# Will this change to a Trainium2 kernel pass its check?

The kernel runs 3 model parts in a row (gemma, jetmoe, whisper) on the 8 cores of one Trainium2 chip. It is written with Tile and Bass and kept as a source tree under src/, which a build step joins into one file. The check builds it, runs it in the instruction-level simulator with the race detector on, and compares the outputs with a reference. The source before the change passes.

## The change

~~~diff
--- a/src/common/plan.py
+++ b/src/common/plan.py
@@ -132,7 +132,7 @@
         "self_pT": 6,
         "self_mix": 5,
         "memT": (0, 1),
-        "kv_beside_sums": (4, 1),
+        "kv_beside_sums": (1, 4),
         "kv": (2, 3, 4),
         "kv_last": (6, 7),
         "columns": (5, 6),
--- a/src/whisper/order.py
+++ b/src/whisper/order.py
@@ -28,16 +28,15 @@
 def first_keys(k, banks):
     k.kv_banks, k.psum = "kv_beside_sums", borrowed(banks)
     k.bg = Background(k, kv_units(k), reads)
-    k.bg.run("T00 T01 k_bias K00 T10 T11 K01 K10 K11")
+    k.bg.run("T00 T01 k_bias T10 T11")
     k.bg.settle()
     k.psum = k.map.bank
 def first_norm(k, meanwhile):
     ln1_normalize(k)
-    k.bg.run("T20 T21")
+    k.bg.run("K00 K01 T20 T21")
     k.bg.settle()
-    k.warm(2, 4)
     ln1_transpose(k)
-    k.bg.run("K20 K21")
+    k.bg.run("K10 K11")
     k.bg.settle()
     out = residual_columns(k)
     project_qkv(k, 0)
@@ -54,35 +53,34 @@
     self_scores(k, 0)
     self_scores(k, 1)
     evacuate_v(k)
-    run("T30 T31 M0")
-    k.warm(1, 0)
+    run("K20 K21 T30")
+    k.warm(1, 1)
     self_softmax(k, 0)
     self_softmax(k, 1)
     self_mix_transpose(k, (0, 1))
-    k.warm(1, 0)
+    k.warm(1, 1)
     self_mix_o(k)
     gather_mix_o(k)
-    run("K30")
+    run("M0")
     self_transposes_c(k)
+    run("T31")
+    self_scores(k, 2)
     run("T40")
-    self_scores(k, 2)
-    run("T41")
     self_softmax(k, 2)
-    run("K31 T50")
+    run("K30 T41")
     self_mix_transpose(k, (2,))
     k.warm(1, 4)
     self_mix_c(k)
     gather_mix_c(k)
     row_tables(k)
     clear_middle_head(k)
-    run("T51 M2 K40")
-    k.bg.settle()
-    swap_k(k, 0, 4)
+    run("K31 T50 K40")
 def first_residual(k):
     run = k.bg.run
-    run("own K41")
+    run("own M2 T51")
+    swap_k(k, 0, 4)
     k.res1 = residual(k, "residual", k.xb, 4, 0, "res1")
-    o_projection(k, lambda: run("K50"), lambda: run("K51"))
+    o_projection(k, lambda: run("K41 K50"), lambda: run("K51"))
 def queries(k):
     bg = k.bg
     bg.run("norms M4 v_bias")
@@ -106,13 +104,13 @@
     swap_v(k, f, f + 1)
 def scores(k):
     cross_scores(k, 0)
-    cross_qc_tile(k)
     cross_softmax(k, 0)
     value(k, 2)
+    value(k, 3)
+    cross_qc_tile(k)
     cross_scores(k, 1)
     cross_softmax(k, 1)
     k.nc.scalar.preload_act_table_set("gelu_apprx_tanh_and_others")
-    value(k, 3)
     value(k, 4, load=False)
     cross_norm(k, 0)
     value(k, 5, load=False)
~~~

## Review

The diff reorders calls in src/whisper/order.py: K00 and K01 move behind ln1_normalize, the settle before swap_k(k, 0, 4) goes, and cross_qc_tile moves behind value(k, 3). This look reads that file before the change: what do first_keys, first_norm, the middle and scores run, and in what order?

~~~text
$ cat -n src/whisper/order.py | sed -n '1,80p'
1	from src.common.order import Background, look_back
2	from src.common.spread import feature_columns
3	from src.common.types import P
4	from src.whisper.columns import co_projection, o_projection, residual
5	from src.whisper.config import NK
6	from src.whisper.cross_attn import (
7	    cross_mix, cross_norm, cross_out, cross_q, cross_q_tiles, cross_qc_tile, cross_scores, cross_softmax,
8	    cross_spread, cross_transpose, fold_cq, spread_cq, swap_cq,
9	)
10	from src.whisper.cross_kv import borrowed, kv_units, reads, swap_k, swap_v
11	from src.whisper.layer_norm import ln1_normalize, ln1_transpose
12	from src.whisper.loads import late_loads
13	from src.whisper.mlp import (
14	    down, exchange_partials, final_residual, fold_up, gather_output, mlp, reduce_columns, store,
15	)
16	from src.whisper.prologue import clear_middle_head, constants, core_registers, qkv_bias, residual_columns, row_tables
17	from src.whisper.self_attn import (
18	    evacuate_qk, evacuate_v, gather_mix_c, gather_mix_o, project_qkv, self_mix_c, self_mix_o, self_mix_transpose,
19	    self_scores, self_softmax, self_transposes, self_transposes_c, swap_c,
20	)
21	def before_x(k):
22	    k.nc.scalar.preload_act_table_set("natural_log_exp_and_others")
23	    constants(k)
24	    core_registers(k)
25	def spread_vectors(k):
26	    feature_columns(k, k.rowsA, k.lnA, k.map.bank("ln_rows", [P, NK, 2]))()
27	    qkv_bias(k)
28	def first_keys(k, banks):
29	    k.kv_banks, k.psum = "kv_beside_sums", borrowed(banks)
30	    k.bg = Background(k, kv_units(k), reads)
31	    k.bg.run("T00 T01 k_bias K00 T10 T11 K01 K10 K11")
32	    k.bg.settle()
33	    k.psum = k.map.bank
34	def first_norm(k, meanwhile):
35	    ln1_normalize(k)
36	    k.bg.run("T20 T21")
37	    k.bg.settle()
38	    k.warm(2, 4)
39	    ln1_transpose(k)
40	    k.bg.run("K20 K21")
41	    k.bg.settle()
42	    out = residual_columns(k)
43	    project_qkv(k, 0)
44	    project_qkv(k, 1)
45	    out()
46	    evacuate_qk(k)
47	    swap_c(k)
48	    project_qkv(k, 2)
49	    meanwhile()
50	    k.kv_banks = "kv"
51	def self_attention(k):
52	    run, k.bg.loads = k.bg.run, late_loads(k)
53	    self_transposes(k)
54	    self_scores(k, 0)
55	    self_scores(k, 1)
56	    evacuate_v(k)
57	    run("T30 T31 M0")
58	    k.warm(1, 0)
59	    self_softmax(k, 0)
60	    self_softmax(k, 1)
61	    self_mix_transpose(k, (0, 1))
62	    k.warm(1, 0)
63	    self_mix_o(k)
64	    gather_mix_o(k)
65	    run("K30")
66	    self_transposes_c(k)
67	    run("T40")
68	    self_scores(k, 2)
69	    run("T41")
70	    self_softmax(k, 2)
71	    run("K31 T50")
72	    self_mix_transpose(k, (2,))
73	    k.warm(1, 4)
74	    self_mix_c(k)
75	    gather_mix_c(k)
76	    row_tables(k)
77	    clear_middle_head(k)
78	    run("T51 M2 K40")
79	    k.bg.settle()
80	    swap_k(k, 0, 4)
~~~

It showed that first_keys sets k.psum to borrowed(banks) and sets it to k.map.bank at line 33, with K00 to K11 between; the change moves those K units past line 33. Line 10 imports borrowed, kv_units, reads and swap_k from src/whisper/cross_kv.py. Which psum function, banks and tiles do the T and K units use there, and what does reads say?

~~~text
$ cat -n src/whisper/cross_kv.py | sed -n '1,80p'
1	from itertools import count
2	from src.common.matmul import accumulate, affine, copy, turn
3	from src.common.types import ACT, ALU, BF16, DVE, F32, P, ts
4	from src.whisper.config import HF, NF, NK
5	from src.whisper.prologue import vector_units
6	def borrowed(tiles):
7	    def place(what, shape, dtype, turn):
8	        bank, (p, *dims) = tiles[turn % len(tiles)][:], shape
9	        bank = bank if dtype == F32 else bank.bitcast(dtype)
10	        if len(dims) == 1:
11	            return bank[0:p, 0 : dims[0]]
12	        return bank[0:p, 0 : dims[0] * dims[1]].rearrange("p (a c) -> p a c", a=dims[0])
13	    return place
14	def transpose(k, f, half):
15	    def unit():
16	        pt = k.psum("memT", [P, 5, P], BF16, half)
17	        k.last = turn(k.nc, k.const.ident, [(pt[:, a, :], k.mem[f][:, 5 * half + a :: NK]) for a in range(5)])
18	        dst = k.memT[:, 5 * half : 5 * half + 5, ts(f, P)]
19	        return lambda: copy(k.nc, (DVE, ACT)[half], dst, pt[:])
20	    return unit
21	def k_heads(k, f, n, bank):
22	    cell = {}
23	    dst, bias = k.kn[:, HF * n + 128 * f : HF * n + 128 * f + 128], k.b_ckf[:, n : n + 1]
24	    cols = slice(192 * n, 192 * n + 128)
25	    def multiply(half):
26	        pairs = [(k.w_ck[half][:, a, cols], k.memT[:, 5 * half + a, ts(f, P)]) for a in range(5)]
27	        k.last = accumulate(k.nc, cell["ps"][:], pairs, first=half == 0, last=half == 1)
28	    def first():
29	        cell["ps"] = bank([P, P])
30	        multiply(0)
31	    def second():
32	        multiply(1)
33	        ps = cell["ps"]
34	        if n == 0:
35	            return lambda: k.nc.vector.tensor_scalar(out=dst, in0=ps[:], scalar1=bias, scalar2=None, op0=ALU.add)
36	        return lambda: affine(k.nc, ACT, dst, ps[:], 1.0, bias)
37	    def whole():
38	        first()
39	        return second()
40	    return first, second, whole
41	def k_middle(k, f, bank):
42	    def unit():
43	        ps = bank([P, P])
44	        for a in range(NK):
45	            for b in range(2):
46	                k.nc.tensor.matmul(
47	                    ps[64 * b : 64 * b + 64, :], lhsT=k.w_ck[a // 5][:, a % 5, 128:192],
48	                    rhs=k.memT[:, a, ts(f + b, P)], start=a == 0, stop=a == NK - 1,
49	                )
50	        def out():
51	            for b in range(2):
52	                half = slice(64 * b, 64 * b + 64)
53	                affine(k.nc, ACT, k.kco[0:64, ts(f + b, P)], ps[half, :], 1.0, k.b_ckf[half, 2:3])
54	        return out
55	    return unit
56	def v_frames(k, f, bank):
57	    cell = {}
58	    def pairs(half):
59	        return [(k.memT[:, 5 * half + a, ts(f, P)], k.w_cv[half][:, a, :]) for a in range(5)]
60	    def first():
61	        cell["ps"] = bank([P, 320])
62	        k.last = accumulate(k.nc, cell["ps"][:], pairs(0), last=False)
63	    def second():
64	        ps = cell["ps"]
65	        k.last = accumulate(k.nc, ps[:], pairs(1), first=False)
66	        return lambda: k.nc.vector.tensor_tensor(out=k.vn[:, f, :], in0=ps[:], in1=k.b_cvb[:], op=ALU.add)
67	    return first, second
68	def reads(name, pending):
69	    return pending[0] == "T" and name[0] != "T" and pending[1] == name[1]
70	def kv_units(k):
71	    turns = count()
72	    def bank(shape):
73	        return k.psum(k.kv_banks, shape, F32, next(turns))
74	    units = vector_units(k, bank)
75	    for f in range(NF):
76	        v = v_frames(k, f, bank)
77	        for n in range(2):
78	            units[f"T{f}{n}"] = transpose(k, f, n)
79	            for part, unit in zip(("a", "b", ""), k_heads(k, f, n, bank)):
80	                units[f"K{f}{n}{part}"] = unit
~~~

K00 to K11 each take their bank by next(turns) from k.psum(k.kv_banks) (lines 71 to 73), and memT uses turn = half (line 16); so K00 to K11, once moved, draw kv_beside_sums from k.map.bank, in the same turns as before, since their order stays and T units take none. The file goes on at line 81: what do the M and V units, swap_k and swap_v write?

~~~text
$ cat -n src/whisper/cross_kv.py | sed -n '81,140p'
81	            units[f"V{f}{n}"] = v[n]
82	        if f % 2 == 0:
83	            units[f"M{f}"] = k_middle(k, f, bank)
84	    return units
85	def swap_k(k, lo, hi):
86	    at = slice(128 * lo, 128 * hi)
87	    def moves(par):
88	        other = (1 - par) * HF
89	        return [
90	            (1, [(k.kx[:, at], k.kn[:, other + 128 * lo : other + 128 * hi]), (k.kcr[0:64, at], k.kco[0:64, at])])
91	        ]
92	    k.ex.swap(moves).wait()
93	def swap_v(k, lo, hi):
94	    tiles = range(lo, hi)
95	    def moves(par):
96	        own, other = (0, 192) if par == 0 else (192, 0)
97	        to_sibling = [(k.vr[:, f, 0:128], k.vn[:, f, other : other + 128]) for f in tiles]
98	        to_sibling += [(k.vr[:, f, 128:192], k.vn[:, f, 128:192]) for f in tiles]
99	        return [(1, to_sibling), (0, [(k.vo[:, f, :], k.vn[:, f, own : own + 128]) for f in tiles])]
100	    k.ex.swap(moves).wait()
~~~

Background, imported at src/whisper/order.py line 1 from src/common/order.py, runs every unit name moved in the diff, and settle is dropped before swap_k. When does run emit an output copy that a unit returns, what does reads force out, and what does settle flush?

~~~text
$ cat -n src/common/order.py | sed -n '1,75p'
1	from concourse import mybir
2	from src.common.types import P
3	def run(steps, count=None):
4	    while count is None or count > 0:
5	        try:
6	            next(steps)
7	        except StopIteration:
8	            return
9	        if count is not None:
10	            count -= 1
11	def start_after(tc, what, earlier, reason="keep bulk loads out of the exchange's way"):
12	    data = mybir.DependencyInfo(mybir.DependencyClass.Sync, mybir.DependencyReason.DATA)
13	    tc.add_manual_dep(what, earlier.ins.name, data, reason=reason)
14	def ignore(tc, later, earlier, reason):
15	    for one in earlier:
16	        tc.declare_no_dep(later.ins, one.ins, reason=reason)
17	def look_back(nc, tiles):
18	    nc.sync.keepalive_nop([nc.sync.lower_ap(tile[:]) for tile in tiles])
19	WIDTH = 512
20	def make_zeros(k, region):
21	    zeros = k.map.tile(region, "zeros", [P, WIDTH])
22	    k.nc.vector.memset(zeros[:], 0.0)
23	    return zeros
24	class Warm:
25	    def __init__(self, k, zeros, place=None):
26	        self.k, self.zeros = k, zeros
27	        self.place = place or (lambda bank: k.map.bank(bank, [P, WIDTH]))
28	    def __call__(self, count, bank):
29	        out, zeros = self.place(bank), self.zeros
30	        for _ in range(count):
31	            self.k.nc.tensor.matmul(out[:], zeros[:, 0:P], zeros[:], start=True, stop=True)
32	class Background:
33	    def __init__(self, k, units, needs):
34	        self.k, self.units, self.needs = k, units, needs
35	        self.evacuate, self.pending = None, ""
36	        self.loads = []
37	    def run(self, names, load=True):
38	        for name in names.split():
39	            assert not self.pending or not self.needs(name, self.pending), (name, self.pending)
40	            after = self.units.pop(name)()
41	            self.settle()
42	            self.evacuate, self.pending = after, name
43	            if self.loads and load:
44	                self.k.stream.behind([self.loads.pop(0)], self.k.last)
45	    def settle(self):
46	        if self.evacuate:
47	            self.evacuate()
48	        self.evacuate, self.pending = None, ""
~~~

The diff swaps kv_beside_sums to (1, 4) in src/common/plan.py beside memT (0, 1). Which banks do the other names of that table use, and does the map give tiles by bank with a release that waits for the former user?

~~~text
$ cat -n src/common/plan.py | sed -n '95,174p'
95	        "row_x": 7,
96	        "row_z": 0,
97	        "sum_y": 0,
98	        "sum_x": 6,
99	        "sum_z": 0,
100	        "x1T": 0,
101	        "r2": 6,
102	        "w_gate": (4, 2),
103	        "w_up": (5, 3),
104	        "w_gate_section": (0, 2, 4),
105	        "w_up_section": (1, 3, 5),
106	        "y2": (6, 7),
107	    },
108	    "jetmoe": {
109	        "route": 5,
110	        "weigh": 4,
111	        "all": tuple(range(N_BANKS)),
112	        "x_turned": (6, 0),
113	        "shared": (0, 0, 6, 0),
114	        "shared_turned": (6, 7),
115	        "shared_rows": (6, 7),
116	        "gathered": (1, 2, 3, 4, 5, 7),
117	        "dense": (1, 2, 3, 6),
118	        "cut": ({"vector": 0, "scalar": 1}, {"vector": 2, "scalar": 3}, {"vector": 4}, {"scalar": 5}),
119	        "turned": ((6, 7), (6, 7), (6, 7), (6, 7)),
120	        "sums": ({"vector": 0, "scalar": 1}, {"vector": 2, "scalar": 3}, {"vector": 2}, {"scalar": 3}),
121	    },
122	    "whisper": {
123	        "ln_rows": 5,
124	        "b_qkv": 4,
125	        "hT": (7, 5),
126	        "x_own": 4,
127	        "qk": 6,
128	        "v": 7,
129	        "qkT": 5,
130	        "qkcT": 7,
131	        "self_scores": (6, 5, 7),
132	        "self_pT": 6,
133	        "self_mix": 5,
134	        "memT": (0, 1),
135	        "kv_beside_sums": (4, 1),
136	        "kv": (2, 3, 4),
137	        "kv_last": (6, 7),
138	        "columns": (5, 6),
139	        "gram": 7,
140	        "cq_rows": 0,
141	        "cq_gb": 5,
142	        "cq": 7,
143	        "cqT": 7,
144	        "cqcT": 5,
145	        "cross_scores": (0, 3),
146	        "cross_pT": (0, 1, 3, 4),
147	        "norm": 0,
148	        "cross_mix": (2, 5),
149	        "upgb": 4,
150	        "x2T": 7,
151	        "up": (0, 1, 2, 3, 4),
152	        "spread3": 6,
153	        "down": (7, 5, 0),
154	        "reduce": 4,
155	    },
156	}
~~~

Background.run emits the new unit, then the former unit's copy (lines 40 to 41), and a T copy stays pending; in the new order K31 and M2 are flushed by T50 and T51 before swap_k(k, 0, 4). Lines 43 to 44 tie late loads to k.last. Who calls first_keys and with what banks, and where are late_loads, vector_units and the map's bank function defined?

~~~text
$ grep -rnE 'first_keys|first_norm|first_residual|def late_loads|def vector_units|def bank|def behind|def preload|kv_banks|def swap\(|kv_last|"memT"|def ln1_|def cross_qc_tile|def cross_softmax|def cross_scores|def residual|def value|banks\b.*=' src
src/jetmoe/dispatch.py:17:    bank = k.bank[k.map.banks("x_turned")[(b, h) == (TB - 1, 1)]]
src/jetmoe/shared.py:45:    banks = k.map.banks("shared_rows")
src/whisper/cross_attn.py:39:def cross_qc_tile(k):
src/whisper/cross_attn.py:43:def cross_scores(k, j):
src/whisper/cross_attn.py:55:def cross_softmax(k, j):
src/whisper/cross_kv.py:16:        pt = k.psum("memT", [P, 5, P], BF16, half)
src/whisper/cross_kv.py:72:    def bank(shape):
src/whisper/cross_kv.py:73:        return k.psum(k.kv_banks, shape, F32, next(turns))
src/whisper/prologue.py:48:def residual_columns(k):
src/whisper/prologue.py:52:def vector_units(k, bank):
src/whisper/order.py:28:def first_keys(k, banks):
src/whisper/order.py:29:    k.kv_banks, k.psum = "kv_beside_sums", borrowed(banks)
src/whisper/order.py:34:def first_norm(k, meanwhile):
src/whisper/order.py:50:    k.kv_banks = "kv"
src/whisper/order.py:81:def first_residual(k):
src/whisper/order.py:101:    k.kv_banks = "kv_last"
src/whisper/order.py:103:def value(k, f, load=True):
src/whisper/plan.py:38:    k.memT = k.map.tile("memT", "memT", [P, NK, HF])
src/whisper/plan.py:39:    k.kn = k.map.tile("memT", "kn", [P, 2 * HF])
src/whisper/columns.py:5:def residual(k, region, res, bias, gain, name, more=None):
src/whisper/loads.py:30:def late_loads(k):
src/whisper/layer_norm.py:6:def ln1_normalize(k):
src/whisper/layer_norm.py:19:def ln1_transpose(k):
src/schedule.py:21:    before_x, first_keys, first_norm, first_residual, mix, mlp_half as whisper_mlp, queries, scores, second_residual,
src/schedule.py:98:    first_keys(w, [j.bank[b] for b in j.map.banks("turned")[0]])
src/schedule.py:111:    first_norm(w, lambda: last_sums(j))
src/schedule.py:115:    first_residual(w)
src/gemma/oproj.py:21:def residual(k, t):
src/common/arena.py:33:    def bank(self, layer, bank, shape, dtype, name):
src/common/arena.py:47:    def banks(self, what):
src/common/arena.py:49:    def bank(self, what, shape, dtype=F32, turn=0):
src/common/stream.py:61:    def behind(self, pieces, earlier):
src/common/plan.py:71:    "memT": _on("slot3", 0, 18432),
src/common/plan.py:134:        "memT": (0, 1),
src/common/plan.py:137:        "kv_last": (6, 7),
src/common/steps.py:12:    def behind(*waits):
src/common/exchange.py:69:    def swap(self, moves):
~~~

The unit names k_bias, own and norms in the diff come from vector_units, imported from src/whisper/prologue.py at src/whisper/cross_kv.py line 5. Which of these take a turn of the bank, what does k_bias write, and what do residual_columns and row_tables use?

~~~text
$ cat -n src/whisper/prologue.py | sed -n '20,99p'
20	    nc.vector.memset(k.second[:, 1:2], 1.0)
21	    nc.vector.memset(k.eps[:], EPS)
22	    for t in (k.QA, k.QB, k.QC):
23	        nc.vector.memset(t[:], 0.0)
24	    with nc.allow_low_precision("sums of one 1 and zeros"):
25	        by_row = k.const.ident[:].rearrange("p (r s) -> p s r", s=16)
26	        nc.vector.tensor_reduce(out=k.every16[:], in_=by_row, axis=AX, op=ALU.add)
27	def clear_middle_head(k):
28	    for t in (k.kco, k.kcr):
29	        k.nc.gpsimd.memset(t[64:128, :], 0.0)
30	def row_tables(k):
31	    nc = k.nc
32	    nc.gpsimd.memset(k.sel[:], 1.0)
33	    nc.gpsimd.memset(k.tok[:], 0.0)
34	    nc.gpsimd.memset(k.tokC[:], 0.0)
35	    for j, n in enumerate((NA, NB)):
36	        select(nc, k.sel[:, j, 0:64], ALU.is_ge, 0.0, n - 1, -1, 0)
37	        select(nc, k.sel[:, j, 64:128], ALU.is_ge, 0.0, -n, 1, 0)
38	        cols = k.tok[:, j, 0:NA] if j == 0 else k.tok[:, j, NA:T]
39	        select(nc, cols, ALU.not_equal, 1.0, 0, 1, -1)
40	        select(nc, cols, ALU.not_equal, 1.0, -n, 1, -1)
41	    select(nc, k.tokC[:], ALU.not_equal, 1.0, -2 * NB, 1, -1)
42	def qkv_bias(k):
43	    ps = k.map.bank("b_qkv", [T, 3, CW])
44	    spread_row(k, ps[:], k.b_qkv[:])
45	    copy(k.nc, ACT, k.b_qkvb[:], ps[:])
46	def own_columns(k, m):
47	    return bass.ds(k.col0 + m, CW // 2, 2)
48	def residual_columns(k):
49	    pt = k.map.bank("x_own", [80, 2, T], BF16)
50	    turn(k.nc, k.const.ident, [(pt[:, m, :], k.x[:, own_columns(k, m)]) for m in range(2)])
51	    return lambda: copy(k.nc, DVE, k.xb[:], pt[:])
52	def vector_units(k, bank):
53	    nc = k.nc
54	    def k_bias():
55	        ps = bank([P, 3])
56	        for n in range(2):
57	            gather_columns(k, ps[:, n : n + 1], k.b_ck[:, 192 * n : 192 * n + 128])
58	        for lo in (0, 64):
59	            gather_columns(k, ps[lo : lo + 64, 2:3], k.b_ck[:, 128:192])
60	        return lambda: copy(nc, DVE, k.b_ckf[:], ps[:])
61	    def norms():
62	        return feature_columns(k, k.rowsB, k.lnB, bank([P, NK, 4]))
63	    def own():
64	        ps = bank([80, 2, 7])
65	        for m in range(2):
66	            product(nc, ps[:, m, 0:4], k.rowsB[:, own_columns(k, m)], k.const.ident[:4, :4])
67	            gather_columns(k, ps[:, m, 4:7], k.rowsO[:, m::2])
68	        return lambda: copy(nc, DVE, k.own[:], ps[:])
69	    def v_bias():
70	        ps = bank([P, 320])
71	        spread_row(k, ps[:], k.b_cv[:])
72	        return lambda: copy(nc, ACT, k.b_cvb[:], ps[:])
73	    return dict(k_bias=k_bias, norms=norms, own=own, v_bias=v_bias)
~~~

The moved units and cross_qc_tile also touch the later part of src/whisper/order.py. What do queries, value and scores run after line 80, and which units follow T51, M2, K41 and K50?

~~~text
$ cat -n src/whisper/order.py | sed -n '79,158p'
79	    k.bg.settle()
80	    swap_k(k, 0, 4)
81	def first_residual(k):
82	    run = k.bg.run
83	    run("own K41")
84	    k.res1 = residual(k, "residual", k.xb, 4, 0, "res1")
85	    o_projection(k, lambda: run("K50"), lambda: run("K51"))
86	def queries(k):
87	    bg = k.bg
88	    bg.run("norms M4 v_bias")
89	    bg.settle()
90	    swap_k(k, 4, 6)
91	    fold_cq(k)
92	    bg.run("V00 V01")
93	    spread_cq(k)
94	    bg.run("V10")
95	    cross_q(k)
96	    bg.run("V11", load=False)
97	    swap_cq(k)
98	    cross_q_tiles(k)
99	    bg.settle()
100	    swap_v(k, 0, 2)
101	    k.kv_banks = "kv_last"
102	    k.res2 = residual(k, "residual2", k.x1f, 5, 2, "res2", more=6)
103	def value(k, f, load=True):
104	    k.bg.run("V%d0 V%d1" % (f, f), load=load)
105	    k.bg.settle()
106	    swap_v(k, f, f + 1)
107	def scores(k):
108	    cross_scores(k, 0)
109	    cross_qc_tile(k)
110	    cross_softmax(k, 0)
111	    value(k, 2)
112	    cross_scores(k, 1)
113	    cross_softmax(k, 1)
114	    k.nc.scalar.preload_act_table_set("gelu_apprx_tanh_and_others")
115	    value(k, 3)
116	    value(k, 4, load=False)
117	    cross_norm(k, 0)
118	    value(k, 5, load=False)
119	def mix(k):
120	    for j, g in ((0, 0), (1, 0), (0, 1), (1, 1)):
121	        cross_transpose(k, j, g)
122	    k.warm(1, 6)
123	    cross_mix(k, [(g, f) for g in range(2) for f in range(4)] + [(0, 4), (1, 4)], first=True)
124	    cross_norm(k, 1)
125	    cross_spread(k)
126	    k.warm(1, 6)
127	    cross_mix(k, [(0, 5), (1, 5)], last=True)
128	    cross_out(k)
129	def second_residual(k):
130	    k.warm(6, 6)
131	    fold_up(k, (0, 1, 2))
132	    co_projection(k, lambda: k.warm(2, 3))
133	    fold_up(k, (3, 4))
134	    k.stream.behind(k.bg.loads, k.sums_sent)
135	    final_residual(k)
136	    k.warm(4, 6)
137	def mlp_half(k):
138	    mlp(k)
139	    down(k)
140	    exchange_partials(k)
141	    k.ex.settle()
142	    k.warm(6, 5)
143	    reduce_columns(k)
144	    gather_output(k)
145	    look_back(k.nc, [k.x_landing, *k.w_qkv, *k.w_ck, *k.mem[:4], k.w_oO, k.w_oC, k.rowsB, k.rowsO, k.b_up])
146	    look_back(k.nc, [*k.landing, k.hid, k.y3])
147	    store(k)
~~~

src/schedule.py line 98 passes two borrowed banks, turned[0] = (6, 7). Hazards: H1, k_bias (turn 0) and T10 (half 0) share one while k_bias is uncopied; H2, later bank turns; H3, sums in banks 0 to 3; H4, late loads; H5, swap_k, cross_qc_tile and exchange order. What stands round lines 98 to 115 there, and are the borrowed banks one plain tile each?

~~~text
$ cat -n src/schedule.py | sed -n '70,128p'
70	    store_gemma(g, range(NT - 1))
71	    look_back(g.nc, [g.out_all[NT - 1]])
72	    add_slots(j, RING)
73	    load_ring(j, EARLY, RING)
74	    store_gemma(g, [NT - 1])
75	    last_tiles(j)
76	    g.map.free("rows")
77	    j.map.free("hidden")
78	    fall_back(j)
79	    j.map.free("keep", "temp")
80	    place_x(w)
81	    gate_projection(j, w.x_landing)
82	    load_ring(j, RING, URGENT)
83	    up_projection(j)
84	def jetmoe_to_whisper(j, w):
85	    def hand_on(k, i):
86	        cols = batch_columns(i)
87	        n = min(cols.stop, D_WHISPER) - cols.start
88	        if n > 0:
89	            to_everyone(k.ex, w.x_landing, slice(cols.start, cols.start + n), k.near[i][0:OWN:TB, 0, 0:n])
90	    rows(j)
91	    place_first(w)
92	    place_keys(w)
93	    load_keys(w)
94	    load_ring(j, URGENT, None)
95	    load_first(w)
96	    w.warm = Warm(w, j.warm.zeros)
97	    before_x(w)
98	    first_keys(w, [j.bank[b] for b in j.map.banks("turned")[0]])
99	    for i in range(LAST):
100	        sum_batch(j, i)
101	        hand_on(j, i)
102	    handed_on = j.last_sum
103	    last_rows(j)
104	    spread_vectors(w)
105	    place_middle(w)
106	    load_second(w, handed_on)
107	    open_exchange(w)
108	    collect_first(j)
109	def whisper(j, w):
110	    place_small(w)
111	    first_norm(w, lambda: last_sums(j))
112	    end(j)
113	    place_late(w)
114	    self_attention(w)
115	    first_residual(w)
116	    store(j, 0)
117	    queries(w)
118	    settle(j)
119	    scores(w)
120	    store(j, 1)
121	    store(j, 2)
122	    mix(w)
123	    second_residual(w)
124	    whisper_mlp(w)
125	def run_program(g, j, w):
126	    gemma(g, j)
127	    gemma_to_jetmoe(g, j)
128	    jetmoe(g, j, w)
~~~

The grep pointed to src/common/arena.py lines 33 to 49, where bank and banks are defined. H1 turns on what those return: does j.map.banks give the tuple as it stands, does a bank call at another turn make a new tile on the same bytes, and what orders the old and new tile of one bank (H2)?

~~~text
$ cat -n src/common/arena.py | sed -n '1,60p'
1	from src.common.plan import BANKS, BANK_BYTES, N_BANKS, PLAN, SBUF_BYTES
2	from src.common.types import BF16, F32, I32
3	_BYTES = {BF16: 2, F32: 4, I32: 4}
4	_ALIGN = 32
5	def bytes_of(shape, dtype):
6	    size = _BYTES[dtype]
7	    for n in shape[1:]:
8	        size *= n
9	    return -(-size // _ALIGN) * _ALIGN
10	class Arena:
11	    def __init__(self, sbuf, psum):
12	        self.sbuf, self.psum = sbuf, psum
13	        self.claims = {}
14	        self.names = set()
15	        self.bank_tiles = 0
16	    def claim(self, layer, region):
17	        key = layer, region
18	        if key not in self.claims:
19	            start, size = PLAN[layer][region]
20	            assert start % _ALIGN == 0 and start + size <= SBUF_BYTES, key
21	            for other, (lo, hi, _) in self.claims.items():
22	                assert start + size <= lo or hi <= start, f"{key} lies on {other}, which is not free"
23	            self.claims[key] = [start, start + size, 0]
24	        return self.claims[key]
25	    def tile(self, layer, region, name, shape, dtype):
26	        claim, size = self.claim(layer, region), bytes_of(shape, dtype)
27	        start, end, used = claim
28	        assert start + used + size <= end, f"{layer} {region}: no room for {name}, {used} + {size} of {end - start}"
29	        assert (layer, name) not in self.names, f"two tiles of {layer} are named {name}"
30	        self.names.add((layer, name))
31	        claim[2] += size
32	        return self.sbuf.tile(list(shape), dtype, name=f"{layer}_{name}", offset=start + used)
33	    def bank(self, layer, bank, shape, dtype, name):
34	        assert 0 <= bank and bank + -(-bytes_of(shape, dtype) // BANK_BYTES) <= N_BANKS
35	        self.bank_tiles += 1
36	        return self.psum.tile(list(shape), dtype, name=f"{layer}_{name}_{self.bank_tiles}", offset=bank * BANK_BYTES)
37	class Space:
38	    def __init__(self, arena, layer):
39	        self.arena, self.layer = arena, layer
40	    def tile(self, region, name, shape, dtype=BF16):
41	        return self.arena.tile(self.layer, region, name, shape, dtype)
42	    def tiles(self, region, specs):
43	        return {name: self.tile(region, name, *spec) for name, *spec in specs}
44	    def free(self, *regions):
45	        for region in regions:
46	            del self.arena.claims[self.layer, region]
47	    def banks(self, what):
48	        return BANKS[self.layer][what]
49	    def bank(self, what, shape, dtype=F32, turn=0):
50	        bank = BANKS[self.layer].get(what, what)
51	        bank = bank[turn % len(bank)] if isinstance(bank, tuple) else bank
52	        return self.arena.bank(self.layer, bank, shape, dtype, what)
~~~

H1 would put a wrong bias in b_ckf, which k_heads adds to the keys, and a shift equal for every key could cancel in the softmax. The names cross_scores, cross_softmax and cross_qc_tile come from src/whisper/cross_attn.py (grep: lines 39 to 55). Do the scores mix own keys kn with sibling keys kx, and which banks and tiles does cross_qc_tile touch (H5)?

~~~text
$ cat -n src/whisper/cross_attn.py | sed -n '1,76p'
1	import concourse.bass as bass
2	from src.common.exchange import slots
3	from src.common.matmul import accumulate, copy, product, scaled_sum, turn
4	from src.common.norms import exponentials, negative_max
5	from src.common.spread import split
6	from src.common.types import ACT, ALU, BF16, DVE, F32, P
7	from src.whisper.config import CW, HF, NA, NB, NK, SCALE, T, TC
8	from src.whisper.layer_norm import token_stats
9	def fold_cq(k):
10	    nc = k.nc
11	    rows = k.map.bank("cq_rows", [2, CW])
12	    pairs = [(k.lnB[:, a, 0:2], k.w_cq[:, a, :]) for a in range(NK)]
13	    k.last = accumulate(nc, rows[:], pairs + [(k.second[:], k.b_cq[:])])
14	    full = k.map.tile("late1", "cq_full", [2, CW], F32)
15	    copy(nc, DVE, full[:], rows[:])
16	    split(nc, k.cq_rows[:, 0, :], k.cq_rows[:, 1, :], full[:])
17	    for n in range(2):
18	        copy(nc, DVE, k.row_of[:, n, :], k.const.ident[0:2, n : n + 1].broadcast_to([2, T]))
19	def spread_cq(k):
20	    ps = k.map.bank("cq_gb", [T, 2, CW])
21	    for n in range(2):
22	        accumulate(k.nc, ps[:, n, :], [(k.row_of[:, n, :], k.cq_rows[:, part, :]) for part in range(2)])
23	    copy(k.nc, ACT, k.cq_gb[:], ps[:])
24	def cross_q(k):
25	    nc = k.nc
26	    ps = k.map.bank("cq", [T, CW])
27	    accumulate(nc, ps[:], [(k.X1[:, a, :], k.w_cq[:, a, :]) for a in range(NK)])
28	    nmean, rstd = token_stats(k, k.ST1, "ln2")
29	    tmp = k.map.tile("late1", "cq_tmp", [T, CW], F32)
30	    scaled_sum(nc, tmp[:], k.cq_gb[:, 0, :], nmean, ps[:])
31	    scaled_sum(nc, k.cq[:], tmp[:], rstd, k.cq_gb[:, 1, :])
32	def cross_q_tiles(k):
33	    pt = k.map.bank("cqT", [P, T], BF16)
34	    turn(k.nc, k.const.ident, [(pt[:], k.cq[:, bass.ds(k.o_at, 128)])])
35	    for tile, n, cols in ((k.QA, NA, slice(0, NA)), (k.QB, NB, slice(NA, T))):
36	        for h in range(2):
37	            p = slice(64 * h, 64 * h + 64)
38	            copy(k.nc, DVE, tile[p, n * h : n * h + n], pt[p, cols])
39	def cross_qc_tile(k):
40	    ptc = k.map.bank("cqcT", [64, TC])
41	    product(k.nc, ptc[:], k.cqc[:], k.const.ident[:T, bass.ds(k.t_at, TC)])
42	    copy(k.nc, DVE, k.QC[0:64, 2 * NB : 120], ptc[:])
43	def cross_scores(k, j):
44	    s = k.map.bank("cross_scores", [120, 3, 512], turn=j)
45	    flat = s[:].rearrange("p b n -> p (b n)")
46	    q = (k.QA, k.QB)[j]
47	    for lo, hi in ((0, 512), (512, 768), (768, 1024), (1024, 1280), (1280, 1536)):
48	        at = lo % HF
49	        if lo < HF:
50	            parts = [(q[:], k.kn[:, bass.ds(k.k_at + at, hi - lo)]), (k.QC[:], k.kco[:, at : at + hi - lo])]
51	        else:
52	            parts = [(q[:], k.kx[:, at : at + hi - lo]), (k.QC[:], k.kcr[:, at : at + hi - lo])]
53	        accumulate(k.nc, flat[:, lo:hi], parts[: 1 + j])
54	    k.scores = flat
55	def cross_softmax(k, j):
56	    jj, w = slice(j, j + 1), 2 * HF // (1 + j)
57	    negative_max(k.nc, k.c_nm[:, jj], k.c_mx[:, jj], k.scores, SCALE)
58	    for n in range(1 + j):
59	        cols = slice(w * n, w * n + w)
60	        exponentials(k.nc, k.P[j][:, cols], k.scores[:, cols], k.c_nm[:, jj], SCALE, k.c_sum[:, j + n : j + n + 1])
61	def cross_transpose(k, j, g):
62	    nc = k.nc
63	    pp = k.map.bank("cross_pT", [P, 6, 120], BF16, turn=2 * j + g)
64	    keys = [slice(128 * kt, 128 * kt + 128) for kt in range(6 * g, 6 * g + 6)]
65	    turn(nc, k.const.ident, [(pp[:, n, :], k.P[j][:, cols]) for n, cols in enumerate(keys)])
66	    dst = k.PT[:, 6 * g : 6 * g + 6, 0:192].rearrange("p n (h t) -> p n h t", h=2)
67	    if j == 0:
68	        copy(nc, DVE, dst[:, :, :, 0:NA], pp[:].rearrange("p n (h t) -> p n h t", h=2))
69	    else:
70	        copy(nc, DVE, dst[:, :, :, NA:T], pp[:, :, 0 : 2 * NB].rearrange("p n (h t) -> p n h t", h=2))
71	        copy(nc, ACT, k.PT[:, 6 * g : 6 * g + 6, 192:240], pp[:, :, 2 * NB : 120])
72	def cross_norm(k, j):
73	    nc = k.nc
74	    if j:
75	        nc.vector.tensor_tensor(out=k.c_sum[:, 1:2], in0=k.c_sum[:, 1:2], in1=k.c_sum[:, 2:3], op=ALU.add)
76	    rl = k.c_rl[:, j : j + 1]
~~~

That grep did not show a tolerance. H1 fires on the printed lines. H2 is clear for the moved K units up to T21 as far as pending copies go; late loads (H4), the sums (H3) and the exchange's own waits (H5) were not opened to the end. Does the check report wrong values from the k_bias copy?

## Verdict

1. The change takes K00 from between k_bias and T10 in first_keys, where psum is borrowed (src/whisper/order.py 29) over two tiles, turned[0] = (6, 7) (src/schedule.py 98; src/common/plan.py 119).
2. Background.run emits the next unit before the former unit's copy (src/common/order.py 40-42).
3. Before: k_bias takes turn 0, tile 0; K00 takes turn 1, tile 1, and settles the k_bias copy; T10 then uses tile 0.
4. Now T10 follows k_bias. memT uses turn half = 0 (src/whisper/cross_kv.py 16), tile 0 again. T10 overwrites columns 0 to 2 of ps, and then the k_bias copy (prologue.py 60) reads them into b_ckf. Both are views of one tile in program order, so no race or released tile is likely; the assert with reads (cross_kv.py 69) ignores k_bias.
5. b_ckf holds bf16 memory pairs read as F32, likely finite. K units add it to keys; cross_scores joins kn with sibling kx (cross_attn.py 50-52), so differing shifts likely survive the softmax.
6. swap_k(0, 4): K31 is copied when T50 runs, M2 when T51 runs, before the swap. K00 and K01 use banks 4 and 1; K01 is settled by T20 before T21 takes bank 1. cross_qc_tile still precedes cross_scores(1).
7. Open: late loads, last_sums' banks, exchange waits, tolerance. Step 4 weighs most: wrong values.

Forecast: wrong values.

## The check

~~~text
tile_stack_gemma_jetmoe_whisper_b.py: 50 modules, 3269 lines
Relative error of output 0 in the simulator: 7.878e-03
Relative error of output 1 in the simulator: 8.921e-03
Relative error of output 2 in the simulator: 6.096e-02
E   AssertionError: relative error 6.096367e-02 > 2e-2 in output 2
E   assert 0.060963670945741684 < 0.02
1 failed
~~~

## Finding the cause

The run reported wrong values: output 2 has relative error 6.096e-02 against a limit of 2e-2, while outputs 0 and 1 stay below it. The output itself does not show which tensor is wrong; the k_bias copy is the cause the lines support. Does exchanging T10 and T11 in first_keys bring output 2 under the limit?

The message names output 2, relative error 6.096e-02 above 2e-2. The likely cause is the new list in first_keys, src/whisper/order.py line 31: "T00 T01 k_bias T10 T11". k_bias draws turn 0, borrowed tile 0; T10 draws half 0, tile 0 as well (src/whisper/cross_kv.py lines 7 to 8 and 16). Background.run (src/common/order.py lines 40 to 42) emits T10 before the pending k_bias copy, so that copy (src/whisper/prologue.py line 60) moves transposed memory into b_ckf, which k_heads and k_middle in cross_kv.py add to the keys. Before the change K00 stood between them on tile 1. With T11 first, k_bias on tile 0 is copied while T11 holds tile 1, and T10 follows on tile 0.

~~~diff
--- a/src/whisper/order.py
+++ b/src/whisper/order.py
@@ -28,7 +28,7 @@
 def first_keys(k, banks):
     k.kv_banks, k.psum = "kv_beside_sums", borrowed(banks)
     k.bg = Background(k, kv_units(k), reads)
-    k.bg.run("T00 T01 k_bias T10 T11")
+    k.bg.run("T00 T01 k_bias T11 T10")
     k.bg.settle()
     k.psum = k.map.bank
 def first_norm(k, meanwhile):
~~~

The check likely passes: the k_bias copy is emitted before T10 takes tile 0, so b_ckf holds the bias again and output 2 likely falls below 2e-2. Outputs 0 and 1 likely stay near 7.9e-03 and 8.9e-03. The late loads and exchange waits, not opened, remain the doubt.

~~~text
tile_stack_gemma_jetmoe_whisper_b.py: 50 modules, 3269 lines
Relative error of output 0 in the simulator: 7.878e-03
Relative error of output 1 in the simulator: 8.921e-03
Relative error of output 2 in the simulator: 1.002e-02
1 passed
~~~

## Why

In src/whisper/order.py the change let T10 follow k_bias directly in first_keys. There k.psum hands out two borrowed tiles: k_bias draws turn 0, T10 draws half 0, hence the same tile. Background.run in src/common/order.py emits the next unit before the pending copy, so T10 wrote its transposes over the bias columns before k_bias copied them into b_ckf, which k_heads and k_middle add to the keys. Output 2 then had relative error 6.096e-02; exchanging only T10 and T11 gave 1.002e-02 and a pass. That ties the failure to this order; neither run printed b_ckf itself, so its contents rest on the source.

In first_keys, the lists that passed gave each two neighbouring units different borrowed tiles, while the list that failed gave k_bias and T10 the same one.

Read before the verdict: src/whisper/order.py:1-80, src/whisper/cross_kv.py:1-80, src/whisper/cross_kv.py:81-140, src/common/order.py:1-75, src/common/plan.py:95-174, src/whisper/prologue.py:20-99, src/whisper/order.py:79-158, src/schedule.py:70-128, src/common/arena.py:1-60, src/whisper/cross_attn.py:1-76.
